# Will this change to a Trainium2 kernel pass its check?

The kernel runs 4 model parts in a row (eva02, gmlpl, whispd, pythia410) on the 8 cores of one Trainium2 chip. It is written with Tile and Bass and kept as a source tree under src/, which a build step joins into one file. The check builds it, runs it in the instruction-level simulator with the race detector on, and compares the outputs with a reference. The source before the change passes.

## The change

~~~diff
--- a/src/eva02/attention.py
+++ b/src/eva02/attention.py
@@ -143,5 +143,4 @@
         self.urge_rows()
         self.run(self.n + 1 - self.round)
         self.env.fill.put(self.s, len(self.env.fill.first), (7, 6, 1, 0))
-        warm(self.env, self.s, self.k, 4)
 
--- a/src/gmlpl/output.py
+++ b/src/gmlpl/output.py
@@ -21,7 +21,7 @@
     return [x, y]
 def own_rows(env, s, p, k, w, x, pair):
     ps = Halves(env.arena, pair, c.OWN, 384)
-    ticks = sum_rows(env, s, k, ps, w.land, w.n, 16, [(k.ones[:, :c.OWN], p.bout), (k.ident[:c.OWN, :c.OWN], x)])
-    s.keep(ticks[-1], w.land, p.bout, k.picks[16][0], k.ident, k.ones)
-    copy_halves(env, s, ps, ticks, w.out)
+    ticks = sum_rows(env, s, k, ps, w.land, w.n, 16, [(k.ones[:, :c.OWN], p.bout), (k.ident[:c.OWN, :c.OWN], x[:c.OWN, :c.D])])
+    s.keep(ticks[-1], w.land, p.bout, k.picks[16][0], k.ident, k.ones, x)
+    return lambda: copy_halves(env, s, ps, ticks, w.out)
 
--- a/src/gmlpl/steps.py
+++ b/src/gmlpl/steps.py
@@ -59,8 +59,7 @@
             s.keep(t, w.part)
 def finish(env, k, p, wave, x, pair):
     with Section(env, f"gmlp_out_{wave}") as s:
-        output.own_rows(env, s, p, k, p.w[wave], x[:c.OWN, :c.D], pair)
-        s.keep(s.now("pe"), x)
+        output.own_rows(env, s, p, k, p.w[wave], x, pair)()
 def store(env, w):
     rows = slice(w.tokens.start, w.tokens.stop)
     env.nc.sync.dma_start(out=env.outs[1][rows, :].rearrange("(i p) d -> i p d", p=128), in_=env.y1[w.tiles[0]:w.tiles[-1] + 1])
--- a/src/pythia410/steps.py
+++ b/src/pythia410/steps.py
@@ -20,11 +20,14 @@
         output.gelu(env, s, p, 3, up)
         attention.place(env, s, p, k, 6, got, [ha, hm])
         prime(env, s, k, Act.Exp)
-def attend(env, k, p):
+def attend(env, k, p, beside):
     with Section(env, "pythia_attend") as s:
         output.down(env, s, p, 0, 0, None)
         x, y = attention.weights(env, s, p, k, (5, 6, 2), None, lambda: output.down(env, s, p, 0, 1, None))
-        output.attention(env, s, p, 0, attention.values(env, s, p, k, (4, 5), x, y))
+        t = attention.values(env, s, p, k, (4, 5), x, y)
+        last = beside(s)
+        output.attention(env, s, p, 0, t)
+        last()
 def finish(env, k, p, idle=0):
     with Section(env, "pythia_out") as s:
         warm(env, s, k, idle)
--- a/src/schedule.py
+++ b/src/schedule.py
@@ -16,6 +16,7 @@
 from src.gmlpl import load as gload
 from src.gmlpl import steps as gmlp
 from src.gmlpl.enter import OwnNorm
+from src.gmlpl.output import own_rows
 from src.gmlpl.pieces import Enter, Pieces as GmlpPieces
 from src.gmlpl.plan import Plan as GmlpPlan
 from src.pythia410 import cache as pcache
@@ -56,10 +57,10 @@
         for part in ea.xn:
             m.gather(part[:], SPREAD, a=16)
     gload.rows(env, g, stream, after=ea.rows[-1])
+    wload.attention_weights(env, w, stream)
     with meet(env, "b", eb.land[:]) as m:
         eva.attend(env, pipe)
         m.scatter(eb.part[:], a=16)
-    wload.attention_weights(env, w, stream, after=eb.land)
     with meet(env, "a", ea.st_all[:]) as m:
         eva.gate_and_sums(env, k, e, 2)
         m.gather(ea.st_rows[:], STATS)
@@ -90,9 +91,8 @@
         m.gather(ga.st_rows[:], STATS)
     wenter.residual_rows(env, w)
     eva.store(env, ea)
-    pload.down(env, q, stream, 0)
+    wload.ffn_weights(env, w, stream)
     wload.output_weights(env, w, stream, "o", after=ga.st_all)
-    wload.ffn_weights(env, w, stream)
     gmlp.project_main(env, k, g, "a")
     eva.collect_hidden(env, k, e, "b")
     down = EvaPieces(env, e, k, eb)
@@ -144,7 +144,8 @@
         pythia.turn_keys(env, k, q, pcache.CHUNKS[3:], (4, 5), (0, 1, 2))
         whisp.finish(env, k, w)
         m.gather(w.y2own[:], whisp.TO_ALL)
-    pload.values(env, q, stream, 0, after=w.y)
+    pload.down(env, q, stream, 0, after=w.y)
+    pload.values(env, q, stream, 0)
     pload.values(env, q, stream, 1)
     eva.finish_rest(env, k, e, 1)
     pcache.tables(env, q)
@@ -155,11 +156,10 @@
         eva.pieces(env, len(env.fill.left))
         m.scatter(gb.part[:], a=16)
         m.gather(eb.out[:], TO_DRAM, a=16)
-        pythia.attend(env, k, q)
-        m.scatter(q.part[:], whisp.TO_OWNERS, a=pc.OWN)
         whisp.store(env, w)
         eva.store(env, eb)
-        gmlp.finish(env, k, g, "b", eb.out, 2)
+        pythia.attend(env, k, q, lambda s: own_rows(env, s, g, k, gb, eb.out, 2))
+        m.scatter(q.part[:], whisp.TO_OWNERS, a=pc.OWN)
         m.gather(gb.out[:], TO_DRAM, a=16)
         pythia.finish(env, k, q)
         m.gather(q.yown[:], whisp.TO_ALL)
~~~

## Review

The diff moves whisper and pythia weight loads, merges the gmlp_out_b section into pythia_attend, and drops a warm in eva attention. Which meets and loads stand around the changed lines within lines 1 to 80 of src/schedule.py, and in which order?

~~~text
$ cat -n src/schedule.py | sed -n '1,80p'
1	from concourse import mybir
2	from concourse.mybir import dt
3	from src.common.constants import Constants
4	from src.common.env import Env
5	from src.common.exchange import SPREAD, STATS, meet
6	from src.common.stream import Stream
7	from src.common.warm import Fill
8	from src.eva02 import config as ec
9	from src.eva02 import load as eload
10	from src.eva02 import steps as eva
11	from src.eva02.attention import Pipeline
12	from src.eva02.ffn import LastSlot, normalize
13	from src.eva02.pieces import Pieces as EvaPieces
14	from src.eva02.plan import Plan as EvaPlan
15	from src.gmlpl import config as gc
16	from src.gmlpl import load as gload
17	from src.gmlpl import steps as gmlp
18	from src.gmlpl.enter import OwnNorm
19	from src.gmlpl.pieces import Enter, Pieces as GmlpPieces
20	from src.gmlpl.plan import Plan as GmlpPlan
21	from src.pythia410 import cache as pcache
22	from src.pythia410 import config as pc
23	from src.pythia410 import load as pload
24	from src.pythia410 import steps as pythia
25	from src.pythia410.plan import Plan as PythiaPlan
26	from src.whispd import config as wc
27	from src.whispd import enter as wenter
28	from src.whispd import load as wload
29	from src.whispd import steps as whisp
30	from src.whispd.plan import Plan as WhispPlan
31	from src.whispd.source import Source
32	ZONES = (("const", 1792), ("front", 43520), ("main", 22528), ("wave_a", 33920), ("wave_b", 44288), ("side", 58496), ("link", 8192))
33	ORDERED = {mybir.EngineType.PE, mybir.EngineType.Activation, mybir.EngineType.DVE, mybir.EngineType.Pool}
34	TO_DRAM = "R (b a) d -> S b (R a) d"
35	def program(env, k, stream, e, g, w, q):
36	    ea, eb, ga, gb = e.w["a"], e.w["b"], g.w["a"], g.w["b"]
37	    pipe = Pipeline(env, e, k, 2)
38	    e.cols2.clear(env)
39	    w.cols.clear(env)
40	    eload.first(env, e, stream)
41	    wload.mask(env, w)
42	    eload.second(env, e, stream)
43	    wload.source(env, w, stream)
44	    eva.project(env, k, e, pipe)
45	    Source(env, w, k, env.fill)
46	    eload.third(env, e, stream)
47	    with meet(env, "a", ea.land[:]) as m:
48	        eva.attend(env, pipe, 4, turn_over=True)
49	        m.scatter(ea.part[:], a=16)
50	    gload.win(env, g, stream, after=ea.land)
51	    eva.columns(env, k, e.cols2, w.cols, warmers=5)
52	    k.select(env)
53	    with meet(env, "a", *[r[:] for r in ea.rows]) as m:
54	        eva.attend(env, pipe, 3)
55	        eva.own_rows(env, k, e, pipe)
56	        for part in ea.xn:
57	            m.gather(part[:], SPREAD, a=16)
58	    gload.rows(env, g, stream, after=ea.rows[-1])
59	    with meet(env, "b", eb.land[:]) as m:
60	        eva.attend(env, pipe)
61	        m.scatter(eb.part[:], a=16)
62	    wload.attention_weights(env, w, stream, after=eb.land)
63	    with meet(env, "a", ea.st_all[:]) as m:
64	        eva.gate_and_sums(env, k, e, 2)
65	        m.gather(ea.st_rows[:], STATS)
66	    eva.low(env, e, "a")
67	    with meet(env, "b", eb.rows[0][:]) as m:
68	        eva.own_norm(env, k, e, "b", 2)
69	        m.gather(eb.xn[0][:], SPREAD, a=16)
70	    eva.pieces(env, 3, (7, 6, 0))
71	    gload.wout(env, g, stream, after=eb.rows[0])
72	    with meet(env, "a", ea.land[:]) as m:
73	        eva.down(env, k, e, "a")
74	        m.scatter(ea.part[:], a=16)
75	    eva.gate_and_seeds(env, k, e, 1)
76	    with meet(env, "a", *[r[:] for r in ga.rows], env.y0[0:2]) as m:
77	        eva.finish(env, k, e, "a", 1, OwnNorm(env, ga))
78	        for part in ga.xn:
79	            m.gather(part[:], SPREAD, a=16)
80	        m.gather(ea.out[:], TO_DRAM, a=16)
~~~

The change shows pythia.attend and gmlp.finish each opening a section, in src/pythia410/steps.py and src/gmlpl/steps.py. What does src/common/env.py set up, and from which modules?

~~~text
$ cat -n src/common/env.py | sed -n '1,80p'
1	from src.common.arena import Arena
2	from src.common.section import Line
3	from concourse import mybir
4	CORES = 8
5	GROUPS = [list(range(CORES))]
6	AX = mybir.AxisListType
7	class Env:
8	    def __init__(self, tc, ins, outs, zones):
9	        self.tc, self.nc, self.ins, self.outs = tc, tc.nc, ins, outs
10	        self.arena = Arena(tc.nc, zones)
11	        self.lines = {n: Line(tc, f"line_{n}") for n in ("pe", "act", "dve", "pool")}
12	        self.rank = {}
13	    def rank_on(self, engine):
14	        key = str(engine.engine)
15	        if key not in self.rank:
16	            self.rank[key] = engine.partition_id()
17	        return self.rank[key]
18	    def src(self, name):
19	        return self.ins[name][tuple(slice(None) for _ in self.ins[name].shape)]
~~~

Lines 59 to 62 of src/schedule.py show the whisper attention weights load placed after meet b, with after=eb.land, and the change puts it before that meet without after=eb.land; it also puts ffn_weights ahead of output_weights. Which tiles do the functions of src/whispd/load.py write?

~~~text
$ cat -n src/whispd/load.py | sed -n '1,80p'
1	from concourse.mybir import AluOpType as Alu
2	from src.whispd import config as c
3	def by_k(env, n):
4	    return env.src("whispd_w_" + n).rearrange("(k p) n -> p k n", p=128)
5	def source(env, p, stream):
6	    s = env.src
7	    stream.load(
8	        [(p.mem, p.mem[:], s("whispd_mem").rearrange("(i p) d -> p i d", p=128))],
9	        [(p.wckv, p.wckv[:, :, i, :], by_k(env, n)) for i, n in enumerate(("ck", "cv"))],
10	        p.cols.loads() + [(p.bv, p.bv[:, i, :], s("whispd_b_" + n).unsqueeze(0)) for i, n in enumerate(("v", "cv"))])
11	def attention_weights(env, p, stream, after=None):
12	    s = env.src
13	    stream.load(
14	        [(p.wqkv, p.wqkv[:, :, i, :], by_k(env, n)) for i, n in enumerate(("k", "q", "v"))],
15	        [(p.wcq, p.wcq[:], by_k(env, "cq"))],
16	        [(p.brow[i], p.brow[i][:], s("whispd_b_" + n).unsqueeze(0)) for i, n in enumerate(("o", "co", "down"))], after=after)
17	def ffn_weights(env, p, stream, after=None):
18	    stream.load([(p.wup, p.wup[:], by_k(env, "up"))], [(p.wdown, p.wdown[:], by_k(env, "down"))], after=after)
19	def output_weights(env, p, stream, name, after=None):
20	    tile = {"o": p.wo, "co": p.wco}[name]
21	    stream.load([(tile, tile[:], by_k(env, name))], after=after)
22	def mask(env, p):
23	    nc = env.nc
24	    nc.gpsimd.memset(p.mask[:], 0.0)
25	    nc.gpsimd.affine_select(out=p.mask[:], in_=p.mask[:], pattern=[[-1, c.T]], compare_op=Alu.is_ge, fill=c.MASK, base=0, channel_multiplier=1)
~~~

The diff shows attention_weights and ffn_weights of whisper moved in time, which could put them on bytes still live. Where does src/whispd/plan.py place its tiles?

~~~text
$ cat -n src/whispd/plan.py | sed -n '1,80p'
1	from src.common.arena import F32
2	from src.common.columns import Columns
3	from src.common.norm import NormBuffers
4	from src.whispd import config as c
5	class Plan:
6	    def __init__(self, env, k):
7	        a, s = env.arena, env.src
8	        t = a["side"].take
9	        self.wckv = t("w_wckv", [128, c.KT, 2, c.COLS])
10	        self.wqkv = t("w_wqkv", [128, c.KT, 3, c.COLS])
11	        env.whisp_kept = a["side"].at
12	        self.wcq = t("w_wcq", [128, c.KT, c.COLS])
13	        self.wup = t("w_wup", [128, c.KT, c.FF])
14	        self.wdown = t("w_wdown", [128, c.FK, c.D])
15	        at = a["side"].at
16	        self.ckt = [t(f"w_ckt{g}", [n, c.SRC]) for g, (_, n) in enumerate(c.GROUPS)]
17	        self.cv = t("w_cv", [128, c.ST, c.COLS])
18	        env.whisp_source = at, a["side"].at
19	        self.bv = t("w_bv", [1, 2, c.COLS])
20	        self.brow = [t(f"w_brow{i}", [1, c.D]) for i in range(3)]
21	        self.mask = t("w_mask", [c.T, c.T])
22	        self.pay = t("w_pay", [c.T, c.PAY], F32)
23	        at = a["side"].at
24	        self.pd = t("w_pd", [c.T, c.D])
25	        self.y2own = t("w_y2own", [c.OWN, c.D])
26	        a["side"].rewind(at)
27	        self.hi = t("w_hi", [c.T, c.D])
28	        self.lo = t("w_lo", [c.T, c.D])
29	        at = env.whisp_outputs = a["side"].at
30	        self.mem = t("w_mem", [128, c.ST, c.D])
31	        self.memt = t("w_memt", [128, c.KT, c.SRC])
32	        end = a["side"].at
33	        a["side"].rewind(at)
34	        self.wo = t("w_wo", [128, c.KT, c.D])
35	        self.wco = t("w_wco", [128, c.KT, c.D])
36	        assert a["side"].at == end
37	        self.hid = t("w_hid", [128, c.FK, c.T])
38	        self.land = t("w_land", [c.T, 1, c.D])
39	        vec = [(n, s("whispd_" + n), 128) for n in ("g_a", "b_a", "g_c", "b_c", "g_m", "b_m", "b_up")]
40	        for n in ("b_q", "b_k", "b_cq", "b_ck"):
41	            vec += [(f"{n}{g}", env.ins["whispd_" + n][x:x + m], m) for g, (x, m) in enumerate(c.GROUPS)]
42	        self.cols = Columns(env, a["side"], "w", 7, vec)
43	        self.tokens(env, k)
44	    def tokens(self, env, k):
45	        zone = env.arena["main"]
46	        zone.rewind(env.main_free)
47	        t = zone.take
48	        at = zone.at
49	        self.mix = t("w_mix", [c.HALF, c.COLS])
50	        zone.rewind(at)
51	        self.pays = t("w_pays", [c.OWN, 8, c.PAY], F32)
52	        after = zone.at
53	        zone.rewind(at)
54	        self.x0 = t("w_x0", [c.OWN, c.D])
55	        self.y1 = t("w_y1", [c.OWN, c.D])
56	        zone.rewind(after)
57	        self.xn2 = t("w_xn2", [c.OWN, c.D])
58	        at = zone.at
59	        self.y = t("w_y", [c.T, c.D])
60	        env.whisp_y = at, zone.at
61	        zone.rewind(at)
62	        self.xb = t("w_xb", [c.T, c.D])
63	        self.xn = t("w_xn", [c.T, c.D])
64	        self.ln = [NormBuffers(zone, f"w_ln{i}", n, c.D, k.power) for i, n in enumerate((c.T, c.T, c.OWN))]
65	        self.ht = t("w_ht", [128, c.KT, c.T])
66	        self.q = [t(f"w_q{g}", [n, c.T]) for g, (_, n) in enumerate(c.GROUPS)]
67	        self.kt = [t(f"w_kt{g}", [n, c.T]) for g, (_, n) in enumerate(c.GROUPS)]
68	        self.v = t("w_v", [c.T, c.COLS])
69	        self.neg = t("w_neg", [c.T, c.HEADS], F32)
70	        self.sum = t("w_sum", [c.T, c.HEADS], F32)
71	        self.p = t("w_p", [c.HALF, c.HEADS, c.T])
72	        self.pt = t("w_pt", [c.T, c.HEADS, c.HALF])
73	        self.mixt = t("w_mixt", [128, c.KT, c.T])
74	        self.cmixt = t("w_cmixt", [128, c.KT, c.OWN])
75	        self.oh = t("w_oh", [c.OWN, c.D])
76	        self.ol = t("w_ol", [c.OWN, c.D])
77	        self.fm = t("w_fm", [c.OWN, 4, 24], F32)
78	        zone = env.arena["wave_a"]
79	        t, start = zone.take, env.block_diagonal
80	        zone.rewind(start)
~~~

src/whispd/plan.py lines 8 to 14 take wckv and then wqkv, wcq, wup and wdown one after another from zone side with no rewind. Who else takes bytes from zone side, whisp_kept or other exported offsets?

~~~text
$ grep -rnE '"side"|whisp_kept|whisp_source|whisp_outputs|main_free|whisp_y|\.rewind\(|Arena\(|block_diagonal' src
src/gmlpl/plan.py:29:            a["wave_" + w].rewind()
src/schedule.py:32:ZONES = (("const", 1792), ("front", 43520), ("main", 22528), ("wave_a", 33920), ("wave_b", 44288), ("side", 58496), ("link", 8192))
src/schedule.py:177:        env.block_diagonal = env.arena["wave_a"].end - 9216
src/common/env.py:10:        self.arena = Arena(tc.nc, zones)
src/whispd/plan.py:8:        t = a["side"].take
src/whispd/plan.py:11:        env.whisp_kept = a["side"].at
src/whispd/plan.py:15:        at = a["side"].at
src/whispd/plan.py:18:        env.whisp_source = at, a["side"].at
src/whispd/plan.py:23:        at = a["side"].at
src/whispd/plan.py:26:        a["side"].rewind(at)
src/whispd/plan.py:29:        at = env.whisp_outputs = a["side"].at
src/whispd/plan.py:32:        end = a["side"].at
src/whispd/plan.py:33:        a["side"].rewind(at)
src/whispd/plan.py:36:        assert a["side"].at == end
src/whispd/plan.py:42:        self.cols = Columns(env, a["side"], "w", 7, vec)
src/whispd/plan.py:46:        zone.rewind(env.main_free)
src/whispd/plan.py:50:        zone.rewind(at)
src/whispd/plan.py:53:        zone.rewind(at)
src/whispd/plan.py:56:        zone.rewind(after)
src/whispd/plan.py:60:        env.whisp_y = at, zone.at
src/whispd/plan.py:61:        zone.rewind(at)
src/whispd/plan.py:79:        t, start = zone.take, env.block_diagonal
src/whispd/plan.py:80:        zone.rewind(start)
src/whispd/plan.py:82:        zone.rewind(start)
src/whispd/plan.py:85:        zone.rewind(start)
src/whispd/plan.py:87:        zone.rewind(start)
src/pythia410/plan.py:9:        zone.rewind()
src/pythia410/plan.py:12:        assert zone.at <= env.block_diagonal
src/pythia410/plan.py:13:        zone.rewind(env.block_diagonal)
src/pythia410/plan.py:15:        a["front"].rewind()
src/pythia410/plan.py:19:        a["front"].rewind(env.gmlp_positions[0])
src/pythia410/plan.py:22:        zone = a["side"]
src/pythia410/plan.py:23:        zone.rewind()
src/pythia410/plan.py:34:        assert zone.at <= env.whisp_kept
src/pythia410/plan.py:35:        zone.rewind(env.whisp_source[0])
src/pythia410/plan.py:37:        assert zone.at <= env.whisp_source[1]
src/pythia410/plan.py:38:        zone.rewind(env.whisp_outputs)
src/pythia410/plan.py:42:        zone.rewind(env.main_free)
src/pythia410/plan.py:46:        assert zone.at <= env.whisp_y[0]
src/pythia410/plan.py:47:        zone.rewind(env.whisp_y[1])
(42 lines in all)
~~~

src/common/env.py line 10 shows Arena from src/common/arena.py, and the plan lines show take and rewind. How does the arena turn overlapping byte ranges into tiles?

~~~text
$ cat -n src/common/arena.py | sed -n '1,80p'
1	from concourse import mybir
2	BF16, F32, U8 = mybir.dt.bfloat16, mybir.dt.float32, mybir.dt.uint8
3	WIDTH = {BF16: 2, F32: 4, U8: 1}
4	BASE = 16512
5	TOP = 229312
6	HOME = (0, 0, 1, 1, 2, 2, 3, 4)
7	class Zone:
8	    def __init__(self, nc, name, start, end):
9	        self.nc, self.name, self.start, self.end, self.at, self.high = nc, name, start, end, start, start
10	    def take(self, name, shape, dtype=BF16):
11	        size = WIDTH[dtype]
12	        for n in shape[1:]:
13	            size *= n
14	        size = (size + 31) // 32 * 32
15	        assert self.at + size <= self.end, f"zone {self.name}: {name} needs {size} bytes, {self.end - self.at} left"
16	        tensor = self.nc.alloc_sbuf_tensor_at(name, list(shape), dtype, offset=self.at)
17	        self.at += size
18	        self.high = max(self.high, self.at)
19	        return tensor
20	    def rewind(self, to=None):
21	        self.at = self.start if to is None else to
22	class Arena:
23	    def __init__(self, nc, zones):
24	        self.nc = nc
25	        assert nc.sbuf_base <= BASE
26	        self.slab = nc.alloc_sbuf_tensor("arena", [128, TOP - nc.sbuf_base], U8)
27	        at, self.zones = BASE, {}
28	        for name, size in zones:
29	            self.zones[name] = Zone(nc, name, at, at + size)
30	            at += size
31	        assert at <= TOP, f"zones reach {at - TOP} bytes past the end"
32	        self.pairs = [nc.alloc_psum_tensor(f"banks{i}", [128, 1 + (i < 3), 512], F32) for i in range(5)]
33	    def __getitem__(self, name):
34	        return self.zones[name]
35	    def homes(self, banks):
36	        return [self.pairs[i] for i in sorted({HOME[b] for b in banks})]
37	    def bank(self, i, n=512, rows=128):
38	        return self.pairs[HOME[i]][:rows, i % 2 if i < 6 else 0, :n]
39	    def bank16(self, i, n=1024, rows=128):
40	        return self.pairs[HOME[i]][:].bitcast(BF16)[:rows, i % 2 if i < 6 else 0, :n]
41	    def pair(self, i, n=512, rows=128):
42	        return self.pairs[i][:rows, :, :n]
~~~

src/common/env.py line 2 names src/common/section.py as the home of Line. How do Section, ticks, keep and now order the engines, and what must hold at the entry and exit of a section?

~~~text
$ cat -n src/common/section.py | sed -n '1,80p'
1	from collections import namedtuple
2	Tick = namedtuple("Tick", "line n")
3	class Line:
4	    def __init__(self, tc, name, step=1):
5	        self.sem, self.step, self.n = tc.alloc_semaphore(name), step, 0
6	    def mark(self, inst):
7	        inst.then_inc(self.sem, self.step)
8	        self.n += self.step
9	        return Tick(self, self.n)
10	    @property
11	    def now(self):
12	        return Tick(self, self.n)
13	def flat(ticks):
14	    for t in ticks:
15	        if isinstance(t, (list, tuple)) and not isinstance(t, Tick):
16	            yield from flat(t)
17	        elif t is not None:
18	            yield t
19	def wait(engine, *ticks):
20	    top = {}
21	    for t in flat(ticks):
22	        if t.n > top.get(t.line, 0):
23	            top[t.line] = t.n
24	    for line, n in top.items():
25	        engine.wait_ge(line.sem, n)
26	class Section:
27	    def __init__(self, env, name):
28	        self.env, self.name, self.done = env, name, {}
29	        self.lines, self.kept, self.used, self.primed = env.lines, {}, {}, None
30	    def __enter__(self):
31	        for line in self.lines.values():
32	            line.n = 0
33	        self.guard = self.env.tc.tile_critical(name=self.name, done=self.done)
34	        self.guard.__enter__()
35	        return self
36	    def __exit__(self, *error):
37	        if error[0] is None:
38	            self.env.fill.settle(self)
39	            for (_, line), (ap, n) in self.kept.items():
40	                self.done.setdefault((line.sem, n), []).append(ap)
41	            for line in self.lines.values():
42	                if line.n:
43	                    self.done.setdefault((line.sem, line.n), [])
44	        return self.guard.__exit__(*error)
45	    def pe(self, inst):
46	        return self.lines["pe"].mark(inst)
47	    def act(self, inst):
48	        return self.lines["act"].mark(inst)
49	    def dve(self, inst):
50	        return self.lines["dve"].mark(inst)
51	    def pool(self, inst):
52	        return self.lines["pool"].mark(inst)
53	    def now(self, name):
54	        return self.lines[name].now
55	    def keep(self, ticks, *tensors):
56	        for tick in flat([ticks]):
57	            for tensor in tensors:
58	                key = tensor.name, tick.line
59	                if tick.n > self.kept.get(key, (None, 0))[1]:
60	                    self.kept[key] = tensor[:], tick.n
~~~

The diff shows own_rows of src/gmlpl/output.py now returning a function and using PSUM pair 2 inside pythia_attend. What do own_rows and its neighbours do, and what do they import?

~~~text
$ cat -n src/gmlpl/output.py | sed -n '1,40p'
1	from src.common.own import Halves, copy_halves, sum_rows
2	from src.common.section import wait
3	from src.gmlpl import config as c
4	def partial(env, s, p, w, tokens, rows, pair, out, ready, free=None):
5	    nc, a = env.nc, env.arena
6	    ps = a.pair(pair, c.D // 2, rows)
7	    wait(nc.tensor, free)
8	    for h in range(2):
9	        for m in range(c.CK):
10	            wait(nc.tensor, ready[m] if h == 0 else None)
11	            mm = nc.tensor.matmul(ps[:, h, :], lhsT=w.u[:, m, tokens], rhs=p.wout[:, m, h * 384:(h + 1) * 384], start=m == 0, stop=m == c.CK - 1)
12	        t = s.pe(mm)
13	        if h:
14	            wait(nc.scalar, t)
15	            y = s.act(nc.scalar.copy(out[:, 384:768], ps[:, 1, :]))
16	        else:
17	            wait(nc.vector, t)
18	            x = s.dve(nc.vector.tensor_copy(out[:, 0:384], ps[:, 0, :]))
19	    s.keep([x, y], a.pairs[pair])
20	    s.keep(t, w.u, p.wout)
21	    return [x, y]
22	def own_rows(env, s, p, k, w, x, pair):
23	    ps = Halves(env.arena, pair, c.OWN, 384)
24	    ticks = sum_rows(env, s, k, ps, w.land, w.n, 16, [(k.ones[:, :c.OWN], p.bout), (k.ident[:c.OWN, :c.OWN], x)])
25	    s.keep(ticks[-1], w.land, p.bout, k.picks[16][0], k.ident, k.ones)
26	    copy_halves(env, s, ps, ticks, w.out)
~~~

The diff shows pythia.attend calling attention.weights with (5, 6, 2) and values with (4, 5). What do these do with PSUM banks in src/pythia410/attention.py?

~~~text
$ cat -n src/pythia410/attention.py | sed -n '1,80p'
1	from concourse.mybir import AluOpType as Alu
2	from concourse.mybir import ActivationFunctionType as Act
3	from src.common.env import AX
4	from src.common.section import wait
5	from src.pythia410 import config as c
6	def place(env, s, p, k, bank, ready, free=None):
7	    nc = env.nc
8	    ps = env.arena.bank16(bank, 3 * c.B).rearrange("p (a b) -> p a b", a=3)
9	    wait(nc.tensor, ready, free)
10	    for i in range(3):
11	        tr = nc.tensor.transpose(ps[:, i, :], p.qkv[:, i, :], k.ident[:c.B, :c.B])
12	    t = s.pe(tr)
13	    flat, step = p.qd[:].rearrange("p b n -> p (b n)"), 2 * c.B + 1
14	    wait(nc.vector, t)
15	    for h in range(2):
16	        rows = slice(64 * h, 64 * h + 64)
17	        s.dve(nc.vector.tensor_copy(flat[rows, h * c.B:h * c.B + (c.B - 1) * step + 1:step], ps[rows, 0, :]))
18	    u = s.dve(nc.vector.tensor_copy(p.kt[:, :, c.PAST], ps[:, 1, :]))
19	    wait(nc.scalar, u)
20	    v = s.act(nc.scalar.copy(p.vt[:], ps[:, 2, :]))
21	    s.keep(t, p.qkv, k.ident)
22	    s.keep(u, p.qd, p.kt)
23	    s.keep(v, p.vt, *env.arena.homes([bank]))
24	def weights(env, s, p, k, banks, ready, beside, free=None):
25	    nc, n = env.nc, 2 * c.B
26	    ps = env.arena.bank(banks[0], c.KEYS, n)
27	    wait(nc.tensor, ready, free)
28	    for b in range(c.B):
29	        mm = nc.tensor.matmul(ps, lhsT=p.qd[:, b, :], rhs=p.kt[:, b, :], start=b == 0, stop=b == c.B - 1)
30	    t = s.pe(mm)
31	    s.keep(t, p.qd, p.kt)
32	    wait(nc.vector, t)
33	    wait(nc.scalar, s.dve(nc.vector.tensor_reduce(out=p.neg[:], in_=ps, axis=AX.X, op=Alu.max, negate=True)))
34	    e = s.act(nc.scalar.activation(out=p.p[:], in_=ps, func=Act.Exp, bias=p.neg[:], accum_out=p.sum[:]))
35	    s.keep(e, p.neg, *env.arena.homes(banks[:1]))
36	    wait(nc.vector, e)
37	    wait(nc.vector, s.dve(nc.vector.reciprocal(p.sum[:], p.sum[:])))
38	    u = s.dve(nc.vector.tensor_scalar(out=p.p[:], in0=p.p[:], scalar1=p.sum[:], scalar2=None, op0=Alu.mult))
39	    beside()
40	    pt, pn = env.arena.bank16(banks[1], n), env.arena.bank16(banks[2], n, 1)
41	    wait(nc.tensor, u)
42	    t0 = s.pe(nc.tensor.transpose(pt, p.p[:, 0:c.PAST], k.ident[:n, :n]))
43	    t1 = s.pe(nc.tensor.transpose(pn, p.p[:, c.PAST:c.KEYS], k.ident[:n, :n]))
44	    wait(nc.vector, t0)
45	    x = s.dve(nc.vector.tensor_copy(p.pt[:], pt))
46	    wait(nc.scalar, t1)
47	    y = s.act(nc.scalar.copy(p.pn[:], pn))
48	    s.keep(t1, p.p, k.ident)
49	    s.keep(x, p.sum, *env.arena.homes(banks[1:2]))
50	    s.keep(y, *env.arena.homes(banks[2:3]))
51	    return x, y
52	def values(env, s, p, k, banks, ready, new_ready):
53	    nc = env.nc
54	    ps = env.arena.bank(banks[0], 2 * c.B).rearrange("p (b h) -> p b h", h=2)
55	    new = env.arena.bank(banks[1], 2 * c.B)
56	    wait(nc.tensor, ready)
57	    for b in range(c.B):
58	        part, at = divmod(b, c.SPLIT[0])
59	        mm = nc.tensor.matmul(ps[:, b, :], lhsT=p.vc[part][:, at, :], rhs=p.pt[:, b::c.B], start=True, stop=True)
60	    wait(nc.tensor, new_ready)
61	    t = s.pe(nc.tensor.matmul(new, lhsT=k.ones[:], rhs=p.pn[:], start=True, stop=True))
62	    wait(nc.vector, t)
63	    for h in range(2):
64	        rows = slice(64 * h, 64 * h + 64)
65	        u = s.dve(nc.vector.tensor_tensor(out=p.new[rows, :], in0=new[rows, h * c.B:(h + 1) * c.B], in1=p.vt[rows, :], op=Alu.mult))
66	    wait(nc.vector, u)
67	    for h in range(2):
68	        rows = slice(64 * h, 64 * h + 64)
69	        u = s.dve(nc.vector.tensor_tensor(out=p.mixt[rows, :], in0=ps[rows, :, h], in1=p.new[rows, :], op=Alu.add))
70	    s.keep(t, *p.vc, p.pt, p.pn, k.ones)
71	    s.keep(u, p.vt, p.new, *env.arena.homes(banks))
72	    return u
~~~

src/pythia410/attention.py lines 62 to 72 show both reads of banks 4 and 5 on the vector engine with u returned. src/common/arena.py line 6 maps banks 4 and 5 to pair 2, so values at (4, 5) and own_rows with pair 2 share both banks in one section, and beside(s) gets no tick. Do Halves, sum_rows and copy_halves of src/common/own.py wait on the vector engine before their first matmul, and which bytes do they take?

~~~text
$ cat -n src/common/own.py | sed -n '1,70p'
1	from src.common.section import wait
2	def pick(k, n, b, a=16):
3	    wide, at = k.picks[a]
4	    return wide[:, at - a * b:at - a * b + a * n]
5	class Halves:
6	    def __init__(self, arena, pair, rows, width):
7	        self.home, self.rows, self.width = arena.pairs[pair], rows, width
8	        self.step = 32 if rows <= 32 else 64 if rows <= 64 else 0
9	    def __getitem__(self, h):
10	        return self.home[self.step * h:self.step * h + self.rows, h, :self.width]
11	    def cols(self, h):
12	        return slice(h * self.width, (h + 1) * self.width)
13	def seed_rows(env, s, ps, seeds):
14	    for i, (lhs, rhs) in enumerate(seeds):
15	        for h in range(2):
16	            mm = env.nc.tensor.matmul(ps[h], lhsT=lhs, rhs=rhs[:, ps.cols(h)], start=i == 0, stop=False)
17	    return s.pe(mm)
18	def add_rows(env, s, k, ps, land, n, a):
19	    for b in range(n):
20	        for h in range(2):
21	            mm = env.nc.tensor.matmul(ps[h], lhsT=pick(k, n, b, a), rhs=land[:, b, ps.cols(h)], start=False, stop=b == n - 1)
22	    return [s.pe(mm)] * 2
23	def sum_rows(env, s, k, ps, land, n, a, seeds):
24	    seed_rows(env, s, ps, seeds)
25	    return add_rows(env, s, k, ps, land, n, a)
26	def copy_halves(env, s, ps, ticks, out):
27	    nc = env.nc
28	    wait(nc.vector, ticks[0])
29	    x = s.dve(nc.vector.tensor_copy(out[:, ps.cols(0)], ps[0]))
30	    wait(nc.scalar, ticks[1])
31	    y = s.act(nc.scalar.copy(out[:, ps.cols(1)], ps[1]))
32	    s.keep([x, y], out, ps.home)
~~~

src/common/own.py lines 13 to 25 show seed_rows issuing matmuls with no wait, into Halves of pair 2 at columns from 0, so the bank reuse is unguarded by the kernel. src/common/own.py line 8 and src/pythia410/attention.py lines 54 and 55 leave the sizes open. What are B in pythia and OWN and D in gmlpl, so that rows and columns in banks 4 and 5 can be compared?

~~~text
$ grep -rnE '^(B|OWN|D|WAVES|HD|COLS|FF|SPLIT|TILES|CHUNKS|PARTS|CK|CH|TOKENS)\b.*=|^[A-Z, ]+=' src
src/gmlpl/config.py:2:D = 768
src/gmlpl/config.py:3:KT = D // 128
src/gmlpl/config.py:4:CH = 384
src/gmlpl/config.py:5:CK = CH // 128
src/gmlpl/config.py:6:INNER = 3072
src/gmlpl/config.py:7:TILES = 4
src/gmlpl/config.py:8:TOKENS = 128 * TILES
src/gmlpl/config.py:9:EPS = 1e-5
src/gmlpl/config.py:10:WAVES = {"a": (0, 1), "b": (2, 3)}
src/gmlpl/config.py:11:OWN = 32
src/gmlpl/config.py:12:PARTS = {"a": 2, "b": 1}
src/gmlpl/config.py:13:SHARDS = {"gmlpl_g_s0": (ALL8,), "gmlpl_b_s0": (ALL8,), "gmlpl_w_out0": (ALL8, None)}
src/schedule.py:32:ZONES = (("const", 1792), ("front", 43520), ("main", 22528), ("wave_a", 33920), ("wave_b", 44288), ("side", 58496), ("link", 8192))
src/schedule.py:33:ORDERED = {mybir.EngineType.PE, mybir.EngineType.Activation, mybir.EngineType.DVE, mybir.EngineType.Pool}
src/common/norm.py:4:STATS = 6
src/common/warm.py:2:BANK = 7
src/common/arena.py:3:WIDTH = {BF16: 2, F32: 4, U8: 1}
src/common/arena.py:4:BASE = 16512
src/common/arena.py:5:TOP = 229312
src/common/arena.py:6:HOME = (0, 0, 1, 1, 2, 2, 3, 4)
src/common/stream.py:1:RING = 12
src/common/env.py:4:CORES = 8
src/common/env.py:5:GROUPS = [list(range(CORES))]
src/common/env.py:6:AX = mybir.AxisListType
src/common/exchange.py:3:SCATTER = "R (S a) b n -> S (R a) b n"
src/common/exchange.py:4:SPREAD = "R (b a) n -> S (R a) b n"
src/common/exchange.py:5:STATS = "R p f -> S p R f"
src/whispd/config.py:3:D = 768
src/whispd/config.py:4:KT = D // 128
src/whispd/config.py:5:T = 96
src/whispd/config.py:6:HALF = 48
src/whispd/config.py:7:OWN = 12
src/whispd/config.py:8:HEADS = 3
src/whispd/config.py:9:HD = 64
src/whispd/config.py:10:COLS = HEADS * HD
src/whispd/config.py:11:GROUPS = ((0, 128), (128, 64))
src/whispd/config.py:12:SRC = 768
src/whispd/config.py:13:ST = SRC // 128
src/whispd/config.py:14:FF = 384
src/whispd/config.py:15:FK = FF // 128
(81 lines in all)
~~~

gmlpl OWN is 32, so the halves are rows 0 to 31 and 32 to 63. src/pythia410/attention.py lines 54 to 69 size the reads by B, which those lines did not show. What does src/pythia410/config.py say of B?

~~~text
$ grep -rnE '^[A-Z]' src/pythia410/config.py
1:ALL8 = ("core_a", "core_b", "hbm")
2:D = 1024
3:KT = D // 128
4:B = 48
5:OWN = 6
6:HD = 64
7:COLS = 128
8:PAST = 128
9:KEYS = PAST + 1
10:FF = 512
11:FK = FF // 128
12:ROT = 8
13:EPS = 1e-5
14:CHUNK = 8
15:SPLIT = (40, 8)
16:SHARDS = {
~~~

pythia B is 48, so values uses rows 0 to 127 and columns 0 to 95 of banks 4 and 5, overlapping gmlpl rows 0 to 31 and 32 to 63 at columns 0 to 383. src/common/section.py lines 33 to 43 hand tile_critical a done= dict with the kept tensors and the last value of each marked line. No printed line makes the seed matmuls wait for the vector reads, so the overlap in banks 4 and 5 is left unordered by the kernel.

## Verdict

1. The change moves own_rows of gmlpl wave b into pythia_attend, between attention.values and output.attention, and moves loads and stores.
2. PSUM: src/common/arena.py lines 6 and 38 put banks 4 and 5 in pair 2. attention.values (B is 48) uses columns 0 to 95 of both, all 128 rows; the vector engine reads them at src/pythia410/attention.py lines 65 and 69. own_rows writes pair 2, rows 0 to 31 of bank 4 and 32 to 63 of bank 5, columns 0 to 383 (src/common/own.py lines 8 to 10).
3. Before, gmlp.finish was a section of its own, and the kept home at attention.py line 71 made Tile wait for u. Now the same section holds both. beside(s) receives no t, and seed_rows starts with no wait, while output.attention is given t only afterwards. The seed matmuls can overwrite banks that the vector engine still reads: this fires.
4. wqkv, wcq, wup and wdown of whisper lie at fresh side bytes (src/whispd/plan.py lines 8 to 14); pythia reuses side later as aliases.
5. Exchange lowering and the full store queue were not read and stay open, with less weight.

Forecast: data race.

## The check

~~~text
tile_stack_eva02_gmlpl_whispd_pythia410.py: 50 modules, 2727 lines
E   concourse.bass_interp.WorkerRaceCondition: Worker process crashed during simulation: 1 (exit code 1), 2 (exit code 1), 3 (exit code 1), 4 (exit code 1), 5 (exit code 1), 6 (exit code 1), 7 (exit code 1), 8 (exit code 1)
E   Worker 1 raised bass_rust.PsumBankConflict: PSUM bank conflict (core 0): DVE READ(banks2) and the earlier PE WRITE(banks2) both use PSUM bank 5, partitions 32-63, and nothing orders them: the earlier instruction is PE instruction #1276 and engine DVE is only synchronized with PE instructions through #1274. Two engines may not access one 2048-byte PSUM bank within the same 32-partition quadrant at the same time, reads included and whether or not their bytes overlap (here partitions 32-63 on PE and 0-63 on DVE): the bank is one single-ported RAM per partition and the hardware does not arbitrate. On trn2 the NEFF runs to completion and NRT reports TRAINIUM_NC_ERROR_TYPE_PSUM_COLLISION (NRT_EXEC_COMPLETED_WITH_ERR, code 1004), a colliding read can return corrupted data and a colliding Activation or DVE write is mostly dropped; measured for every pairing of a PE write, an Activation read or write and a DVE read or write in one block, clean across quadrants and across banks. Order the two with a semaphore wait, or put them on different banks. (neuron-cc's scheduler fences such pairs, i
E   Prior Instruction I-3445 :  PE Matmult out=[dt.float32@banks2_set+33280:[[1024, 32], [1, 384]]] in=[dt.bfloat16@timed_kernel/g_bout_225_set+384:[[768, 1], [1, 384]], dt.bfloat16@timed_kernel/ones_row_99_set:[[128, 1], [1, 32]]] start_tensor_calc=True stop_tensor_calc=False tile_size=(32, 32) tile_position=(0, 32)  layer=timed_kernel
E   Current Instruction I-3439 : DVE TensorTensor wait:S[line_pe]>=249 out=[dt.float32@timed_kernel/p_new_360_set:[[48, 64], [1, 48]]] in=[dt.float32@banks2_set+512:[[1024, 64], [1, 48]], dt.bfloat16@timed_kernel/p_vt_354_set:[[48, 64], [1, 48]]] op=AluOpType.mult  update:S[line_dve]++1 layer=timed_kernel
E   Prior WRITE AP: PhysicalAccessPattern(ap=[[1024, 32], [1, 384]], offset=33280, dtype=dt.float32, dynamic_ap_info=None, memref='banks2', memsetref='banks2_set', shape_register=None, bass_ap=None)
E   Current READ AP: PhysicalAccessPattern(ap=[[1024, 64], [1, 48]], offset=512, dtype=dt.float32, dynamic_ap_info=None, memref='banks2', memsetref='banks2_set', shape_register=None, bass_ap=None)
E   Prior Instruction Traceback:
E     File "test_sim_stack_eva02_gmlpl_whispd_pythia410.py", line 1161, in test_tile_stack_eva02_gmlpl_whispd_pythia410
E       _rtest()
E     File "test_sim_stack_eva02_gmlpl_whispd_pythia410.py", line 867, in test_tile_stack_eva02_gmlpl_whispd_pythia410
E       _ret = tile_stack_eva02_gmlpl_whispd_pythia410_kernel(tc, ins, outs)
E     File "src/main.py:9, in tile_stack_eva02_gmlpl_whispd_pythia410_kernel
E       schedule__run(tc, ins, outs)
E     File "src/schedule.py:180, in schedule__run
E       schedule__program(env, k, stream, e, g, w, q)
E     File "src/schedule.py:161, in schedule__program
E       pythia410_steps__attend(env, k, q, lambda s: gmlpl_output__own_rows(env, s, g, k, gb, eb.out, 2))
E     File "src/pythia410/steps.py:28, in pythia410_steps__attend
E       last = beside(s)
E     File "src/schedule.py:161, in <lambda>
E       pythia410_steps__attend(env, k, q, lambda s: gmlpl_output__own_rows(env, s, g, k, gb, eb.out, 2))
E     File "src/gmlpl/output.py:24, in gmlpl_output__own_rows
E       ticks = common_own__sum_rows(env, s, k, ps, w.land, w.n, 16, [(k.ones[:, :gmlpl_config__OWN], p.bout), (k.ident[:gmlpl_config__OWN, :gmlpl_config__OWN], x[:gmlpl_config__OWN, :gmlpl_config__D])])
E     File "src/common/own.py:24, in common_own__sum_rows
E       common_own__seed_rows(env, s, ps, seeds)
E     File "src/common/own.py:16, in common_own__seed_rows
E       mm = env.nc.tensor.matmul(ps[h], lhsT=lhs, rhs=rhs[:, ps.cols(h)], start=i == 0, stop=False)
E   Current Instruction Traceback:
E     File "test_sim_stack_eva02_gmlpl_whispd_pythia410.py", line 1161, in test_tile_stack_eva02_gmlpl_whispd_pythia410
E       _rtest()
E     File "test_sim_stack_eva02_gmlpl_whispd_pythia410.py", line 867, in test_tile_stack_eva02_gmlpl_whispd_pythia410
E       _ret = tile_stack_eva02_gmlpl_whispd_pythia410_kernel(tc, ins, outs)
E     File "src/main.py:9, in tile_stack_eva02_gmlpl_whispd_pythia410_kernel
E       schedule__run(tc, ins, outs)
E     File "src/schedule.py:180, in schedule__run
E       schedule__program(env, k, stream, e, g, w, q)
E     File "src/schedule.py:161, in schedule__program
E       pythia410_steps__attend(env, k, q, lambda s: gmlpl_output__own_rows(env, s, g, k, gb, eb.out, 2))
E     File "src/pythia410/steps.py:27, in pythia410_steps__attend
E       t = pythia410_attention__values(env, s, p, k, (4, 5), x, y)
E     File "src/pythia410/attention.py:65, in pythia410_attention__values
E       u = s.dve(nc.vector.tensor_tensor(out=p.new[rows, :], in0=new[rows, h * pythia410_config__B:(h + 1) * pythia410_config__B], in1=p.vt[rows, :], op=pythia410_attention__Alu.mult))
E   (The other workers' errors are in this exception's `raised`, and on stderr.)
1 failed
~~~

## Finding the cause

The check names bank 5 of banks2: a seed matmul of own_rows against the vector read at attention.py line 65, synchronised with tensor instructions through 1274 while 1276 writes. Do the other workers in check.log raise a message of another kind or on another bank?

~~~text
$ grep -rnE 'raised|PSUM bank conflict|RaceCondition|SemaphoreRace' check.log
525:E   concourse.bass_interp.WorkerRaceCondition: Worker process crashed during simulation: 1 (exit code 1), 2 (exit code 1), 3 (exit code 1), 4 (exit code 1), 5 (exit code 1), 6 (exit code 1), 7 (exit code 1), 8 (exit code 1)
526:E   Worker 1 raised bass_rust.PsumBankConflict: PSUM bank conflict (core 0): DVE READ(banks2) and the earlier PE WRITE(banks2) both use PSUM bank 5, partitions 32-63, and nothing orders them: the earlier instruction is PE instruction #1276 and engine DVE is only synchronized with PE instructions through #1274. Two 
572:E   (The other workers' errors are in this exception's `raised`, and on stderr.)
~~~

The message named only pair 2 among the printed lines, and pair 1 holds bank 2, whose read by the scalar engine is waited for at attention.py line 60, and bank 3. Which lines of src use pairs and banks?

~~~text
$ grep -rnE 'fill\.(put|settle|add)|def pieces|bank\(|bank16\(|\.pair\(|Halves\(|eb\.out, 2' src
src/gmlpl/output.py:6:    ps = a.pair(pair, c.D // 2, rows)
src/gmlpl/output.py:23:    ps = Halves(env.arena, pair, c.OWN, 384)
src/gmlpl/project.py:8:            env.nc.tensor.matmul(env.arena.bank(i, c.CH), lhsT=k.ones[:], rhs=p.bv[:], start=True, stop=False)
src/gmlpl/project.py:14:            mm = nc.tensor.matmul(self.env.arena.bank(i, c.CH), lhsT=w.ht[:, kt, i * 128:(i + 1) * 128], rhs=p.win[:, kt, 1, :], start=False, stop=kt == c.KT - 1)
src/gmlpl/project.py:22:            g = s.act(nc.scalar.activation(out=p.v[tile][:], in_=self.env.arena.bank(i, c.CH), func=Act.Gelu_apprx_tanh))
src/gmlpl/project.py:33:        ps = env.arena.bank(banks[m], w.n * 128)
src/gmlpl/steps.py:20:        env.fill.put(s, 2, (7, 3))
src/gmlpl/steps.py:47:        env.fill.put(s, 3, (7, 3, 2))
src/gmlpl/pieces.py:10:            env.fill.add(lambda s, bank, kt=kt: self.turn(s, bank, kt))
src/gmlpl/pieces.py:12:            env.fill.add(lambda s, bank, i=i: self.gate(s, bank, i), needs=i == 0)
src/gmlpl/pieces.py:14:            env.fill.add(lambda s, bank, m=m: self.main(s, bank, m))
src/gmlpl/pieces.py:17:        ps = self.env.arena.bank16(bank, 4 * 128).rearrange("p (j n) -> p j n", j=2)
src/gmlpl/pieces.py:31:        ps = self.env.arena.bank(bank, c.CH)
src/gmlpl/pieces.py:45:        ps = self.env.arena.bank(bank, w.n * 128)
src/gmlpl/pieces.py:68:            fill.add(lambda s, bank, m=m: self.mix(s, bank, m))
src/gmlpl/pieces.py:71:                fill.add(lambda s, bank, i=i, h=h: self.partial(s, bank, i, h), needs=i + h == 0)
src/gmlpl/pieces.py:75:        ps = self.env.arena.bank(bank, t1 - t0)
src/gmlpl/pieces.py:89:        ps = self.env.arena.bank(bank, 384)
src/gmlpl/spatial.py:9:        ps = env.arena.bank16(banks[j % len(banks)], n)
src/gmlpl/spatial.py:42:        nc.tensor.matmul(a.bank(banks[m], t1 - t0), lhsT=k.ones[:], rhs=p.bpos[:, t0:t1], start=True, stop=False)
src/gmlpl/spatial.py:44:        ps = a.bank(banks[m], t1 - t0)
src/schedule.py:161:        pythia.attend(env, k, q, lambda s: own_rows(env, s, g, k, gb, eb.out, 2))
src/common/warm.py:9:        mm = env.nc.tensor.matmul(env.arena.bank(BANK), lhsT=k.ident[:], rhs=from_ident, start=True, stop=True)
src/common/section.py:38:            self.env.fill.settle(self)
src/common/arena.py:37:    def bank(self, i, n=512, rows=128):
src/common/arena.py:39:    def bank16(self, i, n=1024, rows=128):
src/common/rows.py:8:        ps = env.arena.bank16(banks[kt % len(banks)], n * 128)
src/common/columns.py:22:        t = s.pe(env.nc.tensor.transpose(env.arena.bank16(self.bank, self.n), self.rows[:], ident[:self.n, :self.n]))
src/common/columns.py:27:        t = s.dve(env.nc.vector.tensor_copy(self.cols[:], env.arena.bank16(self.bank, self.n)))
src/common/shared_stats.py:6:    ps = env.arena.bank(bank, 128, n)
src/common/shared_stats.py:17:    ps = env.arena.bank(bank, 8 * cols).rearrange("p (r s) -> p r s", r=8)
src/whispd/self_attention.py:14:    ps = a.bank(6, c.COLS, c.T)
src/whispd/self_attention.py:25:    banks = [a.bank(h, c.T, c.HALF) for h in range(c.HEADS)]
src/whispd/self_attention.py:35:    t01 = s.dve(nc.vector.tensor_reduce(out=neg[:, 0:2], in_=a.pair(0, c.T, c.HALF), axis=AX.X, op=Alu.max, negate=True))
src/whispd/self_attention.py:41:    pt = a.bank16(4, c.HEADS * c.HALF, c.T).rearrange("p (h t) -> p h t", h=c.HEADS)
src/whispd/self_attention.py:50:    out = a.bank(5, c.COLS, c.HALF).rearrange("p (h e) -> p h e", h=c.HEADS)
src/whispd/self_attention.py:61:    ps = env.arena.bank16(bank, c.KT * c.T).rearrange("p (k h t) -> p k h t", k=c.KT, h=2)
src/whispd/source.py:8:            fill.add(lambda s, bank, kt=kt: self.turn(s, bank, kt))
src/whispd/source.py:10:            fill.add(lambda s, bank, g=g, halves=halves: self.keys(s, bank, g, halves), needs=halves == (0,))
src/whispd/source.py:12:            fill.add(lambda s, bank, i=i: self.values(s, bank, i))
(125 lines in all)
~~~

check.log holds one conflict message, that of worker 1 on bank 5 of banks2; the errors of the other seven crashed workers are not among the printed lines. The printed part of the bank list holds no line of src/pythia410; the earlier listing shows bank 2 of pair 1 read at attention.py line 47. Does own_rows on pair 1 let the check pass?

PsumBankConflict names bank 5 of banks2, partitions 32 to 63: the prior instruction is a seed matmul of own_rows with g_bout (src/common/own.py line 16), the current one the vector read of new at src/pythia410/attention.py line 65. The changed line 161 of src/schedule.py hands own_rows pair 2, which is banks 4 and 5, the same that src/pythia410/steps.py line 27 gives to values. beside(s) at line 28 is traced after values, and the tensor engine has no wait for the vector tick, so it writes bank 5 while the vector engine still may read it. Pair 1 is free there: bank 2 holds pn, whose scalar read the tensor engine has waited for at attention.py line 60, and bank 3 is not used in this section.

~~~diff
--- a/src/schedule.py
+++ b/src/schedule.py
@@ -158,7 +158,7 @@
         m.gather(eb.out[:], TO_DRAM, a=16)
         whisp.store(env, w)
         eva.store(env, eb)
-        pythia.attend(env, k, q, lambda s: own_rows(env, s, g, k, gb, eb.out, 2))
+        pythia.attend(env, k, q, lambda s: own_rows(env, s, g, k, gb, eb.out, 1))
         m.scatter(q.part[:], whisp.TO_OWNERS, a=pc.OWN)
         m.gather(gb.out[:], TO_DRAM, a=16)
         pythia.finish(env, k, q)
~~~

The conflict in bank 5 should vanish, because own_rows then writes banks 2 and 3, which the tensor engine reaches only after the scalar read of pn. The section pythia_out, also on pair 1, likely waits for the copies through their kept ticks. The check likely passes.

~~~text
tile_stack_eva02_gmlpl_whispd_pythia410.py: 50 modules, 2727 lines
Relative error of output 0 in the simulator: 5.331e-03
Relative error of output 1 in the simulator: 6.434e-03
Relative error of output 2 in the simulator: 7.832e-03
Relative error of output 3 in the simulator: 8.294e-03
1 passed
~~~

## Why

The change traces gmlpl's own_rows inside pythia_attend, straight after attention.values, on pair 2: banks 4 and 5 in src/common/arena.py, the same that values uses. seed_rows in src/common/own.py issues its matmuls without a wait on line_dve, and with both in the same section nothing ordered the tensor engine's write of bank 5 against the vector read of `new` at src/pythia410/attention.py line 65. PsumBankConflict names these two instructions. The passing run differs from the failing one in one argument, pair 1 for pair 2, which bears out the shared pair as the cause; the moved loads and the dropped warm stayed. No run tried a wait on pair 2. In these runs, own_rows for wave b failed on pair 2 in the section of values, and held on pair 2 in its own section after pythia_attend and on pair 1 inside pythia_attend.

Read before the verdict: src/schedule.py:1-80, src/common/env.py:1-80, src/whispd/load.py:1-80, src/whispd/plan.py:1-80, src/common/arena.py:1-80, src/common/section.py:1-80, src/gmlpl/output.py:1-40, src/pythia410/attention.py:1-80, src/common/own.py:1-70.
